# Will this change to a Trainium2 kernel pass its check?

The kernel runs 3 model parts in a row (ditxl, bertb, codegen350) on the 8 cores of one Trainium2 chip. It is written with Tile and Bass and kept as a source tree under src/, which a build step joins into one file. The check builds it, runs it in the instruction-level simulator with the race detector on, and compares the outputs with a reference. The source before the change passes.

## The change

~~~diff
--- a/src/bertb/config.py
+++ b/src/bertb/config.py
@@ -9,5 +9,5 @@
 B_V, B_O, G_A, B_A, B_DOWN, G_M, B_M, B_Q, B_K = 0, 6, 12, 18, 24, 30, 36, 42, 44
 C_GA, C_BA, C_UP, C_DOWN, ROWS = 46, 54, 62, 66, 74
 BROWS, WQKV, WO = 18, 20, 23
-WUP, WDN = (25, 26, 27, 28), (30, 31, 32, 33)
+WUP, WDN = (25, 26, 27, 28), (29, 30, 31, 32)
 
--- a/src/codegen350/config.py
+++ b/src/codegen350/config.py
@@ -5,5 +5,5 @@
 EPS = 1e-5
 PIECE = 24
 GROUP = 8
-KEYS = (34, 35, 24, 29)
+KEYS = (34, 35, 24, 33)
 
--- a/src/ditxl/down.py
+++ b/src/ditxl/down.py
@@ -2,7 +2,7 @@
 from src.common.kernel import ALU
 from src.common.stream import RING
 from src.ditxl import config as c
-BANKS = ((0, 4, 5), (1, 2, 3))
+BANKS = ((0, 4, 5), (2, 3, 1))
 SUM_BANKS = ((6, 7, 6), (1, 2, 1))
 def down(k, u, first, last_chunk):
     t, s, pe, dve = k.t, k.s, k.pe, k.dve
--- a/src/schedule.py
+++ b/src/schedule.py
@@ -75,21 +75,26 @@
     up.gelu(k, 1, 2, 3), up.gelu(k, 1, 3, 1), up.gelu(k, 1, 4, 2)
     ff.up(k), ff.residual(k)
     k.act.preload_act_table_set("natural_log_exp_and_others")
-    keys.turns(k, 3, (6, 7))
+    k.pe.wait_ge(k.s.up_act, 10)
+    down.down(k, 1, 0, 1)
+    k.pe.wait_ge(k.s.bu_act, 2)
+    down.down(k, 1, 1, 2)
     ff.down(k)
-    keys.turned(k, k.pe, 5)
     ff.ln_start(k)
-    down.down(k, 1, 0, 2)
+    k.pe.wait_ge(k.s.dn_dve, 11)
+    keys.turns(k, 3, (0, 3))
     ff.ln_end(k)
     cqkv.hand_over(k)
     k.pool.wait_ge(k.s.x_hand_c, exchange.RECV)
+    keys.turned(k, k.pe, 5)
     out.rows(k, 0)
     down.down(k, 1, 2, 7)
     rot.rotation(k, 5)
     k.pe.wait_ge(k.s.bd_act, 5)
     k.pe.wait_ge(k.s.ro_act, 1)
     keys.turns(k, 5, (6, 7, 0))
-    bout.rows(k, 3)
+    k.pe.wait_ge(k.s.cr_dve, rot.COLUMNS)
+    bout.rows(k, 5)
     keys.turned(k, k.pe, 8)
     down.residual(k, 1)
 def codegen350(k):
@@ -97,14 +102,16 @@
     down.down(k, 1, 7, 8)
     cqkv.ln_end(k)
     k.pe.wait_ge(k.s.cl_act, 2)
-    keys.turns(k, 8, (6, 7, 1))
+    k.pe.wait_ge(k.s.dn_dve, 16)
+    keys.turns(k, 8, (6, 7, 2))
+    k.pe.wait_ge(k.s.br_act, 1)
     k.pe.wait_ge(k.s.cr_dve, rot.ROT)
     k.pe.wait_ge(k.s.ro_act, 2)
     keys.turned(k, k.pe, 11)
     cqkv.products(k)
-    k.pe.wait_ge(k.s.br_act, 1)
+    keys.turns(k, 11, (6,))
+    k.pe.wait_ge(k.s.cq_dve, 3)
     down.down(k, 1, 8, 9)
-    keys.turns(k, 11, (6,))
 def codegen350_scores(k):
     k.act.preload_act_table(ACT.Gelu_apprx_tanh)
     k.pe.wait_ge(k.s.dn_dve, 18)
--- a/src/stream_order.py
+++ b/src/stream_order.py
@@ -18,11 +18,11 @@
     b.up(k, 2)
     wait(s.x_hand1, RECV)
     wait(s.op_pe, 10)
-    b.up(k, 3), g.keys(k, 3), b.down(k, 0)
+    b.up(k, 3), b.down(k, 0), b.down(k, 1)
     wait(s.x_bmix, RECV)
-    b.down(k, 1), b.down(k, 2)
+    b.down(k, 2)
     wait(s.rd_pe, 3)
-    b.down(k, 3), g.keys(k, 0)
+    b.down(k, 3), g.keys(k, 3), g.keys(k, 0)
     wait(s.bo_pe, 3)
     g.qkv(k)
     wait(s.up_pe, 10)
~~~

## Review

The diff reorders calls in src/schedule.py and moves PSUM banks for ditxl down and the keys turns. This look asks what stands around the changed hunk in src/schedule.py: which engine calls come before and after the moved down.down, keys.turns and bout.rows calls.

~~~text
$ cat -n src/schedule.py | sed -n '30,109p'
30	    mod.first_columns(k, 7)
31	    mod.apply_first(k)
32	def ditxl(k):
33	    heads.run(k)
34	    oproj.send_mix(k)
35	    mod.second_total(k, 4)
36	    own.own_rows(k, 4)
37	    bqkv.columns(k, 4)
38	    warm(k, 6, 4)
39	    oproj.project(k, 0), oproj.ln2_start(k, 0), oproj.ln2_end(k, 0), oproj.send_h2(k, 0)
40	    oproj.project(k, 1)
41	    up.up(k, 0)
42	    oproj.ln2_start(k, 1)
43	    up.up(k, 1)
44	    oproj.ln2_end(k, 1), oproj.send_h2(k, 1)
45	    k.act.preload_act_table(ACT.Gelu_apprx_tanh)
46	    up.up(k, 2)
47	    bqkv.fixed(k)
48	    down.residual(k, 0)
49	    down.down(k, 0, 0, 6)
50	    down.down(k, 0, 6, 9)
51	    down.total(k, 0, 0), bqkv.hand_over(k, 0)
52	    down.total(k, 0, 1), bqkv.hand_over(k, 1)
53	    for m in range(2):
54	        up.late(k, m, m + 1), up.gelu(k, 1, m, m + 1)
55	    k.act.preload_act_table_set("natural_log_exp_and_others")
56	def bertb(k):
57	    bqkv.products(k), bqkv.empty(k)
58	    bheads.run(k, lambda: (down.total(k, 0, 2), boproj.residual(k)))
59	    boproj.send_mix(k, 8)
60	    up.late(k, 2, 3)
61	    k.pe.wait_ge(k.s.up_act, 6)
62	    up.late(k, 3, 1)
63	    k.pe.wait_ge(k.s.at_mix, 8)
64	    keys.turns(k, 0, (0, 4, 5))
65	    keys.turned(k, k.pe, 3)
66	    boproj.project(k)
67	    k.pe.wait_ge(k.s.up_act, 7)
68	    up.late(k, 4, 2, 0, 4)
69	    boproj.ln_start(k)
70	    up.late(k, 4, 2, 4)
71	    boproj.ln_end(k)
72	    warm(k, 0, 6)
73	    rot.ranks(k), rot.masks(k)
74	    k.act.preload_act_table(ACT.Gelu_apprx_tanh)
75	    up.gelu(k, 1, 2, 3), up.gelu(k, 1, 3, 1), up.gelu(k, 1, 4, 2)
76	    ff.up(k), ff.residual(k)
77	    k.act.preload_act_table_set("natural_log_exp_and_others")
78	    keys.turns(k, 3, (6, 7))
79	    ff.down(k)
80	    keys.turned(k, k.pe, 5)
81	    ff.ln_start(k)
82	    down.down(k, 1, 0, 2)
83	    ff.ln_end(k)
84	    cqkv.hand_over(k)
85	    k.pool.wait_ge(k.s.x_hand_c, exchange.RECV)
86	    out.rows(k, 0)
87	    down.down(k, 1, 2, 7)
88	    rot.rotation(k, 5)
89	    k.pe.wait_ge(k.s.bd_act, 5)
90	    k.pe.wait_ge(k.s.ro_act, 1)
91	    keys.turns(k, 5, (6, 7, 0))
92	    bout.rows(k, 3)
93	    keys.turned(k, k.pe, 8)
94	    down.residual(k, 1)
95	def codegen350(k):
96	    cqkv.ln_start(k)
97	    down.down(k, 1, 7, 8)
98	    cqkv.ln_end(k)
99	    k.pe.wait_ge(k.s.cl_act, 2)
100	    keys.turns(k, 8, (6, 7, 1))
101	    k.pe.wait_ge(k.s.cr_dve, rot.ROT)
102	    k.pe.wait_ge(k.s.ro_act, 2)
103	    keys.turned(k, k.pe, 11)
104	    cqkv.products(k)
105	    k.pe.wait_ge(k.s.br_act, 1)
106	    down.down(k, 1, 8, 9)
107	    keys.turns(k, 11, (6,))
108	def codegen350_scores(k):
109	    k.act.preload_act_table(ACT.Gelu_apprx_tanh)
~~~

The listing is the source before the change; against it, the diff puts two early down.down chunks before ff.down on the PE queue and moves bout.rows from bank argument 3 to 5. Following the down.down name from the diff, this look asks which banks, weights and waits each chunk uses.

~~~text
$ cat -n src/ditxl/down.py | sed -n '1,80p'
1	from src.common import exchange
2	from src.common.kernel import ALU
3	from src.common.stream import RING
4	from src.ditxl import config as c
5	BANKS = ((0, 4, 5), (1, 2, 3))
6	SUM_BANKS = ((6, 7, 6), (1, 2, 1))
7	def down(k, u, first, last_chunk):
8	    t, s, pe, dve = k.t, k.s, k.pe, k.dve
9	    if first == 0:
10	        if u == 0:
11	            for i in (c.WDN, c.WDN + 1):
12	                pe.wait_ge(k.ring[i % RING], 16 * (i // RING + 1))
13	            pe.wait_ge(s.op_act, 12)
14	        else:
15	            dve.wait_ge(s.sent_ff, 3 * exchange.SENT)
16	    for m in range(first, last_chunk):
17	        if m >= 3:
18	            pe.wait_ge(s.dn_dve, 9 * u + m - 2)
19	        ps = k.bank(BANKS[u][m % 3])[:, :384]
20	        for j, n in enumerate(c.CHUNKS):
21	            if m == 0:
22	                pe.wait_ge(s.up_act, 5 * u + j + 1)
23	            mm = pe.matmul(ps, t.d_wdn[:n, j, 128 * m : 128 * m + 128], t.d_hid[:n, j, :], start=j == 0, stop=j == 4)
24	        mm.then_inc(s.dn_pe, 1)
25	        dve.wait_ge(s.dn_pe, 9 * u + m + 1)
26	        dve.tensor_copy(t.d_part[:, :, m, :], ps.rearrange("p (s l) -> p s l", s=8)).then_inc(s.dn_dve, 1)
27	        if m % 3 == 2:
28	            p = m // 3
29	            k.pool.wait_ge(s.dn_dve, 9 * u + m + 1)
30	            f = slice(m - 2, m + 1)
31	            exchange.scatter(k, (t.d_pr0, t.d_pr1)[u][:, :, f, :], t.d_part[:, :, f, :], getattr(s, f"x_ff_{u}{p}"), "R p S m l -> S p R m l", s.sent_ff)
32	def residual(k, u):
33	    t, dve = k.t, k.dve
34	    dve.tensor_tensor(t.d_r[:, u], t.d_r[:, u], t.d_mbd[:].unsqueeze(2).to_broadcast([128, c.KC, c.L]), ALU.add).then_inc(k.s.rd_dve, 1)
35	def total(k, u, p):
36	    t, s, pe, dve = k.t, k.s, k.pe, k.dve
37	    ps = k.bank(SUM_BANKS[u][p])[:, : 3 * c.L]
38	    f = slice(3 * p, 3 * p + 3)
39	    pe.wait_ge(getattr(s, f"x_ff_{u}{p}"), exchange.RECV)
40	    if u == 0:
41	        pe.wait_ge(s.up_act, 5)
42	    else:
43	        pe.wait_ge(s.dn_dve, 18)
44	    if p == 2:
45	        pe.wait_ge(s.rd_dve, 10 * u + 4)
46	    for r in range(8):
47	        mm = pe.matmul(ps, t.ident[:], (t.d_pr0, t.d_pr1)[u][:, r, f, :], start=r == 0, stop=r == 7)
48	    mm.then_inc(s.rd_pe, 1)
49	    dve.wait_ge(s.rd_pe, 3 * u + p + 1)
50	    if p == 0:
51	        dve.wait_ge(s.rd_dve, 10 * u + 1)
52	    for m in range(3):
53	        j = 3 * p + m
54	        dve.scalar_tensor_tensor(t.d_y[:, u, j, :], ps[:, c.L * m : c.L * m + c.L], t.d_mod[:, 3, j : j + 1], t.d_r[:, u, j, :], ALU.mult, ALU.add).then_inc(s.rd_dve, 1)
~~~

With u=1 the new banks are 2 for m=0, 3 for m=1, 1 for m=2, and the first three chunks have no bank wait. DVE waits for sent_ff at m=0. The next question, from ff.up and ff.down in the diff: which banks and semaphores does src/bertb/ff.py use around these chunks?

~~~text
$ cat -n src/bertb/ff.py | sed -n '1,75p'
1	from src.common.kernel import ACT, ALU
2	from src.common.norm_t import Norm, affine, center, copies, mean_pe, scaled, variance
3	from src.common.stream import RING
4	from src.bertb import config as c
5	UP, DOWN, STATS = (0, 3, 1), (4, 5), (6, 7)
6	PER = c.HC // 3
7	def up(k):
8	    t, s, pe, act = k.t, k.s, k.pe, k.act
9	    pe.wait_ge(s.rows_u, 16)
10	    at = lambda q, i: k.bank(UP[q])[:, c.L * i : c.L * i + c.L]
11	    for q in range(3):
12	        if q:
13	            pe.wait_ge(s.up_act, 7 + q)
14	        for i in range(PER):
15	            m = PER * q + i
16	            pe.matmul(at(q, i), t.b_up[:], t.ident[: c.HC, m : m + 1].to_broadcast([c.HC, c.L]), start=i == 0, stop=False, skip_group_check=True)
17	    for q in range(3):
18	        for i in range(PER):
19	            m = PER * q + i
20	            if m % 6 == 0:
21	                n = c.WUP[m // 6]
22	                w = (t.b_wup0, t.b_wup1, t.b_wup2, t.b_wup3)[m // 6]
23	                pe.wait_ge(k.ring[n % RING], 16 * (n // RING + 1))
24	            for j in range(c.KC):
25	                if m == 0:
26	                    pe.wait_ge(s.bo_dve, 7 + j)
27	                last = pe.matmul(at(q, i), w[:, j, 128 * (m % 6) : 128 * (m % 6) + 128], t.b_x1[:, j, :], start=False, stop=j == c.KC - 1, skip_group_check=True)
28	        last.then_inc(s.bu_pe, 1)
29	        act.wait_ge(s.bu_pe, q + 1)
30	        act.activation(t.b_hid[:, PER * q : PER * q + PER, :], k.bank(UP[q])[:, : PER * c.L].rearrange("p (m l) -> p m l", l=c.L), ACT.Gelu_apprx_tanh).then_inc(s.bu_act, 1)
31	def residual(k):
32	    t, s, dve = k.t, k.s, k.dve
33	    dve.wait_ge(s.bo_dve, 12)
34	    dve.tensor_tensor(t.b_x1b[:], t.b_x1[:], t.b_cols[:, c.B_DOWN : c.B_DOWN + 6].unsqueeze(2).to_broadcast([128, c.KC, c.L]), ALU.add).then_inc(s.bd_dve, 1)
35	def down(k):
36	    t, s, pe, dve = k.t, k.s, k.pe, k.dve
37	    for q in range(3):
38	        pe.wait_ge(s.bu_act, q + 1)
39	        for n in ((0, 1), (2,), (3,))[q]:
40	            n = c.WDN[n]
41	            pe.wait_ge(k.ring[n % RING], 16 * (n // RING + 1))
42	        for f in range(c.KC):
43	            out = k.bank(DOWN[f // 3])[:, c.L * (f % 3) : c.L * (f % 3) + c.L]
44	            for j in range(PER * q, PER * q + PER):
45	                w = (t.b_wdn0, t.b_wdn1, t.b_wdn2, t.b_wdn3)[j // 6]
46	                last = pe.matmul(out, w[:, j % 6, 128 * f : 128 * f + 128], t.b_hid[:, j, :], start=j == 0 and f % 3 == 0, stop=j == c.HC - 1, skip_group_check=True)
47	            if q == 2 and f % 3 == 2:
48	                last.then_inc(s.bd_pe, 1)
49	    dve.wait_ge(s.bd_dve, 1)
50	    for g in range(2):
51	        dve.wait_ge(s.bd_pe, g + 1)
52	        f = slice(3 * g, 3 * g + 3)
53	        out = k.bank(DOWN[g])[:, : 3 * c.L].rearrange("p (f l) -> p f l", l=c.L)
54	        dve.tensor_tensor(t.b_r[:, f, :], out, t.b_x1b[:, f, :], ALU.add).then_inc(s.bd_dve, 1)
55	def ln(k):
56	    t, s = k.t, k.s
57	    return Norm(t.b_r[:], t.b_rb[:], t.b_c[:], t.b_sq[:], t.b_rstd[:], t.b_t[:], t.eps5[:], c.D, STATS, (s.bd_pe, s.bd_dve, s.bd_act), {"pe": 2, "dve": 1, "act": 0})
58	def ln_start(k):
59	    m = ln(k)
60	    copies(k, m, 2), mean_pe(k, m, 2), center(k, m, 2)
61	def ln_end(k):
62	    m, t = ln(k), k.t
63	    variance(k, m, 2), scaled(k, m, 2), affine(k, m, 2, t.b_y[:], t.b_cols[:, c.G_M : c.G_M + 6], t.b_cols[:, c.B_M : c.B_M + 6])
~~~

In src/bertb/ff.py, ff.up uses banks 0, 3, 1, ff.down banks 4, 5 and the norm banks 6, 7; bank 3 is read by the gelu behind bu_act 2. Open hazards: bank 2 at m=0, the weight ring order, a DVE or PE cycle through sent_ff, the bout.rows and keys banks. What waits guard the loads in src/stream_order.py?

~~~text
$ cat -n src/stream_order.py | sed -n '1,60p'
1	from src.bertb import load as b
2	from src.codegen350 import load as g
3	from src.common.exchange import RECV
4	from src.ditxl import load as d
5	def stream(k):
6	    s, wait = k.s, k.sp.wait_ge
7	    d.first(k)
8	    d.rows(k)
9	    d.second(k)
10	    b.rows(k)
11	    b.first(k)
12	    g.rows(k)
13	    g.keys(k, 2)
14	    wait(s.x_mix0, RECV)
15	    b.up(k, 0), b.up(k, 1)
16	    wait(s.at_pv, 2)
17	    wait(s.x_h2_02, RECV)
18	    b.up(k, 2)
19	    wait(s.x_hand1, RECV)
20	    wait(s.op_pe, 10)
21	    b.up(k, 3), g.keys(k, 3), b.down(k, 0)
22	    wait(s.x_bmix, RECV)
23	    b.down(k, 1), b.down(k, 2)
24	    wait(s.rd_pe, 3)
25	    b.down(k, 3), g.keys(k, 0)
26	    wait(s.bo_pe, 3)
27	    g.qkv(k)
28	    wait(s.up_pe, 10)
29	    g.keys(k, 1)
30	    wait(s.bu_pe, 3)
31	    g.ff(k, 0)
32	    wait(s.x_hand_c, RECV)
33	    wait(s.bd_pe, 2)
34	    for i in range(4):
35	        g.values(k, i)
36	    g.ff(k, 1), g.out(k)
37	    wait(s.late_v, 96)
~~~

The new calls pass banks to keys.turns and bout.rows, and the stream loads use ring counts. From these diff names, this look asks where src names WUP, WDN, b_wup, d_part and the ring counts, with their waits.

~~~text
$ grep -rnE 'def (turns|turned|keys|rotation|rows|late)|KEYS|RING|b_wdn|b_wup|WDN|WUP|k_wk|d_part' src
src/ditxl/down.py:3:from src.common.stream import RING
src/ditxl/down.py:11:            for i in (c.WDN, c.WDN + 1):
src/ditxl/down.py:12:                pe.wait_ge(k.ring[i % RING], 16 * (i // RING + 1))
src/ditxl/down.py:26:        dve.tensor_copy(t.d_part[:, :, m, :], ps.rearrange("p (s l) -> p s l", s=8)).then_inc(s.dn_dve, 1)
src/ditxl/down.py:31:            exchange.scatter(k, (t.d_pr0, t.d_pr1)[u][:, :, f, :], t.d_part[:, :, f, :], getattr(s, f"x_ff_{u}{p}"), "R p S m l -> S p R m l", s.sent_ff)
src/ditxl/stats.py:3:from src.common.stream import RING
src/ditxl/stats.py:8:    dve.wait_ge(k.ring[i % RING], 16 * (i // RING + 1))
src/ditxl/config.py:14:X, WM1, WK, WO, WM2, XO, WUP, WDN = (0, 1, 4, 5, 6, 7), 2, 8, 9, 11, 13, 15, 16
src/ditxl/plan.py:33:def rows(at):
src/ditxl/plan.py:52:        ("d_hid", [128, 5, 384], BF, "upc", "cqkv"), ("d_part", every, BF, "dnc", "cattn"), ("d_pr1", every, BF, "oproj", "cattn"),
src/ditxl/mod.py:4:from src.common.stream import RING
src/ditxl/mod.py:25:    pe.wait_ge(k.ring[load % RING], 16 * (load // RING + 1))
src/ditxl/mod.py:31:    pe.wait_ge(k.ring[load % RING], 16 * (load // RING + 1))
src/ditxl/mod.py:37:def rows(k, ps, n, mine, out, pe_at, dve_at):
src/ditxl/own.py:2:from src.common.stream import RING
src/ditxl/own.py:8:        pe.wait_ge(k.ring[i % RING], 16 * (i // RING + 1))
src/ditxl/up.py:3:from src.common.stream import RING
src/ditxl/up.py:9:        pe.wait_ge(k.ring[c.WUP % RING], 16 * (c.WUP // RING + 1))
src/ditxl/up.py:23:def late(k, m, bank, first=0, last_chunk=c.KC):
src/ditxl/load.py:1:from src.common.stream import RING, issue, issue_by_rank
src/ditxl/load.py:11:    k.act.wait_ge(k.ring[x % RING], 16 * (x // RING + 1))
src/ditxl/load.py:13:def late_rows(k):
src/ditxl/load.py:17:def rows(k):
src/ditxl/load.py:48:    issue(k, c.WUP, [(t.d_wup[:], kp(g("w_up"))), (t.d_wdn[:, :4, :], kp(wdn[0:512, :])), (t.d_wdn[:64, 4, :], wdn[512:576, :])])
src/ditxl/qkv.py:2:from src.common.stream import RING
src/ditxl/qkv.py:19:    pe.wait_ge(k.ring[c.WK % RING], 16 * (c.WK // RING + 1))
src/ditxl/out.py:5:def rows(k, u):
src/ditxl/oproj.py:4:from src.common.stream import RING
src/ditxl/oproj.py:30:            pe.wait_ge(k.ring[i % RING], 16 * (i // RING + 1))
src/common/stream.py:1:RING = 8
src/common/stream.py:2:NAMES = [f"stream{i}" for i in range(RING)]
src/common/stream.py:5:        if i >= RING:
src/common/stream.py:6:            k.sp.wait_ge(k.ring[i % RING], 16 * (i // RING))
src/common/stream.py:7:        k.sp.dma_start(dst, src).then_inc(k.ring[i % RING], 16)
src/common/stream.py:10:        if i >= RING:
src/common/stream.py:11:            k.sp.wait_ge(k.ring[i % RING], 16 * (i // RING))
src/common/stream.py:14:            k.sp.dma_start(dst, src).then_inc(k.ring[i % RING], 16)
src/bertb/ff.py:3:from src.common.stream import RING
src/bertb/ff.py:21:                n = c.WUP[m // 6]
src/bertb/ff.py:22:                w = (t.b_wup0, t.b_wup1, t.b_wup2, t.b_wup3)[m // 6]
(69 lines in all)
~~~

The ring numbers fit the new order: WUP 25 to 28, WDN 29 to 32, KEYS 33 and 34, if each takes one number. The b.down(k, 1) load now precedes wait x_bmix, so its memory may hold live data. Where does src place b_wdn1 and its neighbours?

~~~text
$ grep -rnE 'b_wdn|b_wup|c_keys|c_k[0-9]|b_hid|Region|region|offset' src
src/common/arena.py:27:    return SimpleNamespace(**{n: nc.alloc_sbuf_tensor_at(n, list(s), d, offset=BASE + o) for n, s, d, o, _, _ in plan})
src/plan.py:50:SCORES = NOT_FIRST | {"c_k0", "c_k1", "c_k2", "c_k3", "c_qbd", "c_hT", "c_wup", "c_nm", "b_cols", "ident", "d_pr1", "d_mod", "d_r", "d_y", "d_out"}
src/build.py:89:            self.edits.append((n.lineno, n.col_offset, n.end_col_offset, new))
src/build.py:95:                self.edit(n.lineno, n.col_offset, n.id, new)
src/build.py:103:                        self.edits.append((a.lineno, a.col_offset, a.end_col_offset, f"{a.name} as {self.prefix}{short}"))
src/build.py:105:                        self.edits.append((a.lineno, a.col_offset, a.end_col_offset, f"{a.name}, {short} as {self.prefix}{short}"))
src/build.py:108:            self.edits.append((n.lineno, n.col_offset, n.end_col_offset, "global " + ", ".join(self.prefix + x for x in n.names)))
src/build.py:112:            self.edit(n.lineno, line.index(n.name.encode(), line.index(b"class " if isinstance(n, ast.ClassDef) else b"def ", n.col_offset) + 4), n.name, self.prefix + n.name)
src/bertb/ff.py:22:                w = (t.b_wup0, t.b_wup1, t.b_wup2, t.b_wup3)[m // 6]
src/bertb/ff.py:30:        act.activation(t.b_hid[:, PER * q : PER * q + PER, :], k.bank(UP[q])[:, : PER * c.L].rearrange("p (m l) -> p m l", l=c.L), ACT.Gelu_apprx_tanh).then_inc(s.bu_act, 1)
src/bertb/ff.py:45:                w = (t.b_wdn0, t.b_wdn1, t.b_wdn2, t.b_wdn3)[j // 6]
src/bertb/ff.py:46:                last = pe.matmul(out, w[:, j % 6, 128 * f : 128 * f + 128], t.b_hid[:, j, :], start=j == 0 and f % 3 == 0, stop=j == c.HC - 1, skip_group_check=True)
src/bertb/plan.py:12:        ("b_wup0", UP, BF, "load", "bup"), ("b_wup1", UP, BF, "load", "bup"),
src/bertb/plan.py:15:    return run(at, ("b_wup2", UP, BF, "oproj", "bup"), ("b_wup3", UP, BF, "oproj", "bup"), ("b_wdn0", DN, BF, "oproj", "bdn"))
src/bertb/plan.py:17:    return run(at, ("b_wdn3", DN, BF, "bqkv", "bdn"))
src/bertb/plan.py:19:    return run(at, ("b_wdn1", DN, BF, "upc", "bdn"), ("b_wdn2", DN, BF, "upc", "bdn"), ("b_out", [L, D], BF, "bout", "bout"))
src/bertb/plan.py:21:    return run(at, ("b_hid", [128, HC, L], BF, "bup", "bdn"), ("b_x1b", [128, KC, L], F32, "bup", "bdn"))
src/bertb/load.py:25:    up, dn = (t.b_wup0, t.b_wup1, t.b_wup2, t.b_wup3)[i], (t.b_wdn0, t.b_wdn1, t.b_wdn2, t.b_wdn3)[i]
src/codegen350/load.py:11:    issue(k, c.KEYS[i], [piece(k, "k_past", i, (k.t.c_k0, k.t.c_k1, k.t.c_k2, k.t.c_k3)[i])])
src/codegen350/keys.py:7:    return (t.c_k0, t.c_k1, t.c_k2, t.c_k3)[b // c.PIECE], b % c.PIECE
~~~

src/bertb/plan.py gives b_wdn1 and b_wdn2 in one run from stage upc and b_wdn3 from stage bqkv. The offsets of these runs were not printed. This look asks, over src/plan.py, where the runs start.

~~~text
$ grep -rnE 'plan\.|run\(|BF,|F32,|F8|return |def |STAGES|at\b|= \[?[0-9(]' src/plan.py
6:BF, F32 = mybir.dt.bfloat16, mybir.dt.float32
8:CONST, at = run(
10:    ("ident", [128, 128], BF, f, z), ("ones", [128, 128], BF, f, z), ("ident_f", [128, 128], F32, f, z), ("eps6", [128, 1], F32, f, z), ("eps5", [128, 1], F32, f, z),
12:D_COLS, at = d.columns(at)
13:B_COLS, at = b.columns(at)
14:C_CONSTS, EARLY_AT = c.consts(at)
16:D_FF, b_ff_at = d.ff(EARLY_AT)
17:B_FF, k0_at = b.ff(b_ff_at)
18:K0, k0_end = c.key(k0_at, 0, "oproj")
22:C_WEIGHTS, weights_end = c.weights(b_ff_at)
24:ff_at = MIDDLE_AT + 20736
27:V3, _ = c.values(b_ff_at + 18432, 3)
29:B_OVER_UP, k1_at = b.over_up(ff_at)
30:K1, k1_end = c.key(k1_at, 1, "bup")
33:B_FIRST, k2_at = b.first(FIRST_AT)
36:K2, k3_at = c.key(k2_at, 2, "load")
37:K3, end = c.key(k3_at, 3, "load")
41:assert received_end <= EARLY_AT + 2 * 6912 and k0_end <= MIDDLE_AT and weights_end <= k0_at and over_wo_end <= ff_at and k1_end <= ff_at + 10368
42:assert c_acts_end <= k2_at and acts_end <= FIRST_AT, (c_acts_end - k2_at, acts_end - FIRST_AT)
43:assert FREE >= 0, FREE
~~~

The offsets of the runs decide which tiles b_wdn1 overlays. This look asks for the ditxl tile layout in src/ditxl/plan.py, the file that printed d_hid, d_part and d_pr1 with their stages.

~~~text
$ cat -n src/ditxl/plan.py | sed -n '1,75p'
1	from concourse import mybir
2	from src.common.arena import run
3	from src.ditxl.config import D, E, KC, L, M1, M2, NT, ROWS, T
4	BF, F32 = mybir.dt.bfloat16, mybir.dt.float32
5	def columns(at):
6	    col = [128, KC]
7	    return run(
8	        at,
9	        ("d_rows", [ROWS, 128], BF, "load", "ln1"), ("d_cols", [128, ROWS], F32, "ln1", "cattn"), ("d_bm", [128, M2], F32, "ln1", "attn"),
10	        ("d_rows1", [M1, 128], BF, "load", "ln1"), ("d_b1", [128, M1], F32, "ln1", "ln1"), ("d_cond", [2, 128], BF, "load", "ln1"), ("d_cc", [128, 2], F32, "ln1", "ln1"),
11	        ("d_th", [128, 2], F32, "ln1", "ln1"), ("d_half", [128, 2], F32, "ln1", "ln1"), ("d_silu", [128, 2], BF, "ln1", "attn"),
12	        ("d_m1", [128, M1], F32, "ln1", "ln1"), ("d_m1r", [M1, 128], F32, "ln1", "ln1"),
13	        ("d_sh1", col, F32, "ln1", "qkv"), ("d_sc1", col, F32, "ln1", "qkv"),
14	        ("d_m2", [128, M2], F32, "qkv", "attn"), ("d_m2r", [M2, 128], F32, "qkv", "attn"),
15	        ("d_mod", [128, 4, KC], F32, "attn", "cattn"), ("d_mbo", col, F32, "attn", "oproj"), ("d_mbd", col, F32, "attn", "cattn"),
16	        ("d_st", [128, NT, 3, 6], F32, "ln1", "ln1"), ("d_mv", [128, NT, 2], F32, "ln1", "ln1"), ("d_rs", [128, NT], F32, "ln1", "ln1"),
17	        ("d_nmax", [128, 2 * NT], BF, "attn", "attn"), ("d_rec", [128, NT, 1], F32, "attn", "attn"),
18	    )
19	def early(at):
20	    x, at = run(at, ("d_x", [128, NT, D], BF, "load", "ln1"), ("d_xh", [128, 3, D], BF, "ln1", "ln1"))
21	    p, _ = run(x[0][3], ("d_pT", [128, 2, NT, T], BF, "attn", "attn"))
22	    qk, _ = run(x[0][3], ("d_qk", [128, NT, 288], BF, "qkv", "qkv"))
23	    xt, at = run(at, ("d_xT", [128, KC, T], BF, "ln1", "ln1"), ("d_wm1", [128, 128 * M1], BF, "load", "ln1"), ("d_wm1b", [16, 128 * M1], BF, "load", "ln1"))
24	    w, _ = run(xt[0][3], ("d_wm2", [128, 128 * M2], BF, "qkv", "attn"), ("d_wm2b", [16, 128 * M2], BF, "qkv", "attn"))
25	    rest, at = run(
26	        at,
27	        ("d_hT", [128, KC, T], BF, "ln1", "qkv"), ("d_wqkv", [128, 3, KC, 144], BF, "load", "qkv"),
28	        *((f"d_{n}T{h}", [128, T], BF, "load", "attn") for n in "qk" for h in range(2)), ("d_vA", [128, NT, 2, E + 1], BF, "load", "attn"),
29	    )
30	    return x + p + qk + xt + w + rest, at
31	def middle(at):
32	    return run(at, ("d_wo", [128, KC, D], BF, "load", "oproj"), ("d_wup", [128, KC, 576], BF, "load", "boproj"), ("d_wdn", [128, 5, D], BF, "load", "cqkv"))
33	def rows(at):
34	    ch, f = [128, 2, KC, L], "oproj"
35	    first, mid = run(
36	        at,
37	        ("d_mix", [128, NT, 144], BF, "attn", "attn"), ("d_mr", [L, 2, 8, 144], BF, "load", f), ("d_xo", [2 * L, D], BF, "load", f),
38	        ("d_xb", ch, F32, "attn", f), ("d_mT", ch, BF, f, f), ("d_rb", ch, BF, f, f), ("d_c", ch, BF, f, f),
39	        ("d_sq", ch, BF, f, f), ("d_rstd", [128, 2, L], F32, f, f), ("d_t", ch, BF, f, f),
40	    )
41	    blocks, _ = run(mid, ("d_m1a", [M1, 8, 128], F32, "load", "ln1"), ("d_m2a", [M2, 8, 128], F32, "load", "attn"))
42	    last, end = run(
43	        mid,
44	        ("d_h2", ch, BF, f, "upn"), ("d_out", [L, 2, D], BF, "upn", "cattn"), ("d_r", ch, F32, f, "cattn"), ("d_y", ch, BF, "dnc", "cattn"),
45	    )
46	    return first + blocks + last, end
47	def ff(at):
48	    every = [128, 8, KC, L]
49	    return run(
50	        at,
51	        ("d_h2a0", every, BF, "oproj", "upn"), ("d_pr0", every, BF, "oproj", "upn"), ("d_h2a1", every, BF, "oproj", "boproj"),
52	        ("d_hid", [128, 5, 384], BF, "upc", "cqkv"), ("d_part", every, BF, "dnc", "cattn"), ("d_pr1", every, BF, "oproj", "cattn"),
53	    )
~~~

src/plan.py sets ff_at to MIDDLE_AT + 20736, and ditxl/plan.py runs d_h2a0, d_pr0, d_h2a1, d_hid from one start. The grep hid the base of the b_wdn1 run. This look asks which base each run takes, lines 1 to 60.

~~~text
$ cat -n src/plan.py | sed -n '1,60p'
1	from concourse import mybir
2	from src.common.arena import BASE, END, run
3	from src.bertb import plan as b
4	from src.codegen350 import plan as c
5	from src.ditxl import plan as d
6	BF, F32 = mybir.dt.bfloat16, mybir.dt.float32
7	f, z = "load", "cout"
8	CONST, at = run(
9	    0,
10	    ("ident", [128, 128], BF, f, z), ("ones", [128, 128], BF, f, z), ("ident_f", [128, 128], F32, f, z), ("eps6", [128, 1], F32, f, z), ("eps5", [128, 1], F32, f, z),
11	)
12	D_COLS, at = d.columns(at)
13	B_COLS, at = b.columns(at)
14	C_CONSTS, EARLY_AT = c.consts(at)
15	EARLY, MIDDLE_AT = d.early(EARLY_AT)
16	D_FF, b_ff_at = d.ff(EARLY_AT)
17	B_FF, k0_at = b.ff(b_ff_at)
18	K0, k0_end = c.key(k0_at, 0, "oproj")
19	B_ROUND0, round0_end = b.over_round0(EARLY_AT)
20	C_RECEIVED, received_end = c.received(round0_end)
21	C_WO, _ = c.wo(EARLY_AT)
22	C_WEIGHTS, weights_end = c.weights(b_ff_at)
23	MIDDLE, ROWS_AT = d.middle(MIDDLE_AT)
24	ff_at = MIDDLE_AT + 20736
25	B_OVER_WO, over_wo_end = b.over_wo(MIDDLE_AT)
26	V012, _ = c.values(MIDDLE_AT, 0, 1, 2)
27	V3, _ = c.values(b_ff_at + 18432, 3)
28	C_VALUES = C_RECEIVED + V012 + V3 + C_WO
29	B_OVER_UP, k1_at = b.over_up(ff_at)
30	K1, k1_end = c.key(k1_at, 1, "bup")
31	ROWS, FIRST_AT = d.rows(ROWS_AT)
32	B_ACTS, acts_end = b.acts(ROWS_AT)
33	B_FIRST, k2_at = b.first(FIRST_AT)
34	C_WQKV, _ = c.wqkv(FIRST_AT)
35	C_ACTS, c_acts_end = c.acts(FIRST_AT + 13824)
36	K2, k3_at = c.key(k2_at, 2, "load")
37	K3, end = c.key(k3_at, 3, "load")
38	PLAN = CONST + D_COLS + B_COLS + C_CONSTS + EARLY + D_FF + B_FF + C_VALUES + C_WEIGHTS + MIDDLE + B_ROUND0 + B_OVER_WO + B_OVER_UP
39	PLAN += C_WQKV + ROWS + B_ACTS + B_FIRST + C_ACTS + K0 + K1 + K2 + K3
40	FREE = END - BASE - end
41	assert received_end <= EARLY_AT + 2 * 6912 and k0_end <= MIDDLE_AT and weights_end <= k0_at and over_wo_end <= ff_at and k1_end <= ff_at + 10368
42	assert c_acts_end <= k2_at and acts_end <= FIRST_AT, (c_acts_end - k2_at, acts_end - FIRST_AT)
43	assert FREE >= 0, FREE
44	LOADED = {"late_f": {"c_wdn"}, "late_v": {"c_v0", "c_v1", "c_v2", "c_v3", "c_wo"}}
45	LATE = LOADED["late_f"] | LOADED["late_v"]
46	NEW = {"c_nmax", "c_mrow", "c_ps", "c_dd", "c_u", "c_mix", "c_part"}
47	SUM = {"c_part", "c_pr", "c_blk", "c_y", "ident"}
48	NOT_FIRST = {"c_sb", "c_hid"}
49	FIRST = {n for n, *_ in PLAN} - LATE - NEW - NOT_FIRST - SUM | {"ident"}
50	SCORES = NOT_FIRST | {"c_k0", "c_k1", "c_k2", "c_k3", "c_qbd", "c_hT", "c_wup", "c_nm", "b_cols", "ident", "d_pr1", "d_mod", "d_r", "d_y", "d_out"}
51	SECOND = NEW | LATE | {"c_sb", "c_nm", "c_p", "c_xm", "c_z", "c_v", "c_hid", "c_hrow", "c_fr", "c_bdn", "ones", "ident"}
~~~

The sizes of the bertb runs and the names of their functions were printed in part. This look asks in src/bertb/plan.py how large the tiles before b_wdn1 are and which function holds the run.

~~~text
$ cat -n src/bertb/plan.py | sed -n '1,60p'
1	from concourse import mybir
2	from src.common.arena import run
3	from src.bertb.config import D, E, FF, HC, KC, L, NT, ROWS, T
4	BF, F32 = mybir.dt.bfloat16, mybir.dt.float32
5	def columns(at):
6	    return run(at, ("b_rows", [ROWS, 128], BF, "load", "qkv"), ("b_cols", [128, ROWS], F32, "qkv", "cout"), ("b_up", [HC, 128], BF, "load", "bup"))
7	UP, DN = [128, KC, 768], [128, 6, D]
8	def first(at):
9	    return run(
10	        at,
11	        ("b_wqkv", [128, 3, KC, 128], BF, "load", "bqkv"), ("b_wo", [128, KC, D], BF, "load", "boproj"), ("b_pT", [128, 2, NT, T], BF, "battn", "battn"),
12	        ("b_wup0", UP, BF, "load", "bup"), ("b_wup1", UP, BF, "load", "bup"),
13	    )
14	def ff(at):
15	    return run(at, ("b_wup2", UP, BF, "oproj", "bup"), ("b_wup3", UP, BF, "oproj", "bup"), ("b_wdn0", DN, BF, "oproj", "bdn"))
16	def over_round0(at):
17	    return run(at, ("b_wdn3", DN, BF, "bqkv", "bdn"))
18	def over_wo(at):
19	    return run(at, ("b_wdn1", DN, BF, "upc", "bdn"), ("b_wdn2", DN, BF, "upc", "bdn"), ("b_out", [L, D], BF, "bout", "bout"))
20	def over_up(at):
21	    return run(at, ("b_hid", [128, HC, L], BF, "bup", "bdn"), ("b_x1b", [128, KC, L], F32, "bup", "bdn"))
22	def acts(at):
23	    ch = [128, KC, L]
24	    return run(
25	        at,
26	        ("b_xa", [128, 8, KC, L], BF, "upc", "bqkv"),
27	        *((f"b_{n}{h}", [128, T], BF, "upc", "battn") for n in ("qT", "kT") for h in range(2)),
28	        ("b_vT", [128, T], BF, "bqkv", "bqkv"), ("b_vA", [128, NT, 2, E + 1], BF, "upc", "battn"),
29	        ("b_nmax", [128, 2 * NT], BF, "battn", "battn"), ("b_rec", [128, NT, 1], F32, "battn", "battn"),
30	        ("b_mix", [128, NT, 128], BF, "battn", "battn"), ("b_mr", [L, 8, 128], BF, "upc", "boproj"), ("b_mT", ch, BF, "boproj", "boproj"),
31	        ("b_xb", ch, F32, "bqkv", "boproj"), ("b_r", ch, F32, "boproj", "bdn"), ("b_rb", ch, BF, "boproj", "bdn"), ("b_c", ch, BF, "boproj", "bdn"),
32	        ("b_sq", ch, BF, "boproj", "bdn"), ("b_rstd", [128, L], F32, "boproj", "bdn"), ("b_t", ch, BF, "boproj", "bdn"),
33	        ("b_x1", ch, BF, "boproj", "bdn"), ("b_y", ch, BF, "bdn", "bout"),
34	    )
~~~

The run over_wo starts at MIDDLE_AT, where d_wo lies, so b_wdn1 shares bytes with d_wo, guarded by op_pe 10. Open are that count, and the banks of turns, rotation, bout.rows and products. Which lines in src/codegen350 name these banks and counters?

~~~text
$ grep -rnE 'k\.bank\(.*|^(BANK|UP|QKV|STATS|PS|COLUMNS|ROT|.*BANKS?) ?=|^[A-Z, ]*(COLUMNS|ROT|STATS)[A-Z, ]*=|s\.(op_pe|cr_dve|cq_dve|br_act)\b' src/codegen350
src/codegen350/ff.py:7:    ps = k.bank(HID)[:, : 4 * c.B].rearrange("p (m b) -> p m b", m=4)
src/codegen350/ff.py:17:    ps = k.bank(HID)[:, : 4 * c.B].rearrange("p (m b) -> p m b", m=4)
src/codegen350/ff.py:25:        o, at = k.bank(SHARE[a])[: c.B, :], slice(512 * a, 512 * a + 512)
src/codegen350/ff.py:30:    o, at = k.bank(SHARE[a])[: c.B, :], slice(512 * a, 512 * a + 512)
src/codegen350/ff.py:38:        o, at = k.bank(SHARE[a])[: c.B, :], slice(512 * a, 512 * a + 512)
src/codegen350/ff.py:43:    act.copy(t.c_part[:, :512], k.bank(SHARE[0])[: c.B, :]).then_inc(s.cf_act, 1)
src/codegen350/ff.py:45:    dve.tensor_copy(t.c_part[:, 512:], k.bank(SHARE[1])[: c.B, :]).then_inc(s.cf_dve, 1)
src/codegen350/ff.py:51:    ps = k.bank(SUM)[: c.B, :128]
src/codegen350/scores.py:6:    return k.bank(bank)[:, : 4 * c.B].rearrange("p (i b) -> p i b", i=4)
src/codegen350/scores.py:10:    pe.wait_ge(s.cq_dve, 3)
src/codegen350/scores.py:20:    tp = k.bank(TURN, dt=BF)[: c.B, :256].rearrange("b (r n) -> b r n", r=2)
src/codegen350/scores.py:21:    own = k.bank(SELF)[: c.B, :2]
src/codegen350/scores.py:23:    pe.wait_ge(s.cq_dve, 4)
src/codegen350/scores.py:34:    row = k.bank(ROW)[0:1, : 2 * c.B].rearrange("p (h b) -> p h b", h=2)
src/codegen350/scores.py:43:    ps, sp = four(k, S), k.bank(SP)[:, : 2 * c.B]
src/codegen350/scores.py:57:    den = k.bank(DEN)[:, : 2 * c.B].rearrange("p (h b) -> p h b", h=2)
src/codegen350/rot.py:7:        dve.memset(t.c_first[:], one).then_inc(s.cr_dve, 1)
src/codegen350/rot.py:8:        dve.memset(t.c_fr[:], one).then_inc(s.cr_dve, 1)
src/codegen350/rot.py:15:        dve.memset(out, value).then_inc(s.cr_dve, 1)
src/codegen350/rot.py:19:    dve.wait_ge(s.cr_dve, 10)
src/codegen350/rot.py:23:            dve.tensor_copy(t.c_row[:, 0, at], t.c_cs[:, 0, :]).then_inc(s.cr_dve, 1)
src/codegen350/rot.py:24:            dve.tensor_scalar(t.c_row[:, 1, at], t.c_cs[:, 1, :], -1.0 if odd else 1.0, None, ALU.mult).then_inc(s.cr_dve, 1)
src/codegen350/rot.py:25:    pe.wait_ge(s.cr_dve, 18)
src/codegen350/rot.py:26:    ps = k.bank(bank)[:, 0:2]
src/codegen350/rot.py:32:    dve.tensor_copy(t.c_csc[:], ps).then_inc(s.cr_dve, 1)
src/codegen350/rot.py:33:    dve.tensor_copy(t.c_swap[:, :, 0], pairs[:, :, 1]).then_inc(s.cr_dve, 1)
src/codegen350/rot.py:34:    dve.tensor_copy(t.c_swap[:, :, 1], pairs[:, :, 0]).then_inc(s.cr_dve, 1)
src/codegen350/rot.py:35:    dve.wait_ge(s.cr_dve, 21)
src/codegen350/rot.py:36:    dve.tensor_scalar(t.c_swap[:], t.c_swap[:], t.c_csc[:, 1:2], None, ALU.mult).then_inc(s.cr_dve, 1)
src/codegen350/rot.py:37:    dve.wait_ge(s.cr_dve, 22)
src/codegen350/rot.py:39:    dve.scalar_tensor_tensor(t.c_rot[:], t.ident[:], t.c_csc[:, 0:1], swapped, ALU.mult, ALU.add).then_inc(s.cr_dve, 1)
src/codegen350/rot.py:40:    dve.wait_ge(s.cr_dve, 23)
src/codegen350/rot.py:43:        dve.tensor_copy(t.c_rot4[:, i, 64 * r : 64 * r + 64], t.c_rot[:, 64 * h : 64 * h + 64]).then_inc(s.cr_dve, 1)
src/codegen350/rot.py:44:    dve.memset(t.c_p[:], 0.0).then_inc(s.cr_dve, 1)
src/codegen350/rot.py:45:COLUMNS, ROT = 19, 28
src/codegen350/qkv.py:5:BANKS = {"q": 0, "k": 4, "v": 5, "qr": 1, "kr": 2}
src/codegen350/qkv.py:6:STATS = (6, 7)
src/codegen350/qkv.py:29:        ps = k.bank(BANKS[n])[:, : c.B]
src/codegen350/qkv.py:39:        act.copy(t.c_v[:, h, :], k.bank(BANKS["v"])[64 * h : 64 * h + 64, : c.B]).then_inc(s.cq_act, 1)
src/codegen350/qkv.py:40:    qr = k.bank(BANKS["qr"])[:, : 4 * c.B].rearrange("p (i b) -> p i b", i=4)
(49 lines in all)
~~~

The count op_pe 10 and the bank uses of bout.rows and out.rows decide two open hazards. Which lines of src name op_pe, br_act or rows?

~~~text
$ grep -rnE 'op_pe|t\.d_wo\b|br_act|br_pe|cr_dve|def project|def rows|^KC|, KC,|(out|row|rot|oproj).*k\.bank' src
src/ditxl/config.py:2:KC = 9
src/ditxl/plan.py:3:from src.ditxl.config import D, E, KC, L, M1, M2, NT, ROWS, T
src/ditxl/plan.py:23:    xt, at = run(at, ("d_xT", [128, KC, T], BF, "ln1", "ln1"), ("d_wm1", [128, 128 * M1], BF, "load", "ln1"), ("d_wm1b", [16, 128 * M1], BF, "load", "ln1"))
src/ditxl/plan.py:27:        ("d_hT", [128, KC, T], BF, "ln1", "qkv"), ("d_wqkv", [128, 3, KC, 144], BF, "load", "qkv"),
src/ditxl/plan.py:32:    return run(at, ("d_wo", [128, KC, D], BF, "load", "oproj"), ("d_wup", [128, KC, 576], BF, "load", "boproj"), ("d_wdn", [128, 5, D], BF, "load", "cqkv"))
src/ditxl/plan.py:33:def rows(at):
src/ditxl/plan.py:34:    ch, f = [128, 2, KC, L], "oproj"
src/ditxl/plan.py:48:    every = [128, 8, KC, L]
src/ditxl/mod.py:37:def rows(k, ps, n, mine, out, pe_at, dve_at):
src/ditxl/mod.py:86:    rows(k, k.bank(bank), c.M2, t.d_m2, t.d_m2r, 4, 7)
src/ditxl/load.py:17:def rows(k):
src/ditxl/load.py:43:    issue(k, c.WO, [(t.d_wo[:, :5, :], wo[:, :5, :]), (t.d_wo[:, 5:, :], wo[:, 5:, :])])
src/ditxl/out.py:5:def rows(k, u):
src/ditxl/oproj.py:15:def project(k, u):
src/ditxl/oproj.py:24:    last.then_inc(s.op_pe, 1)
src/ditxl/oproj.py:25:    dve.wait_ge(s.op_pe, PE * u + 1)
src/ditxl/oproj.py:32:        out = k.bank(GROUP[u][g])
src/ditxl/oproj.py:36:                last = pe.matmul(out[:, c.L * m : c.L * m + c.L], t.d_wo[:, j, 128 * f : 128 * f + 128], t.d_mT[:, u, j, :], start=j == 0, stop=j == c.KC - 1)
src/ditxl/oproj.py:37:        last.then_inc(s.op_pe, 1)
src/ditxl/oproj.py:38:        dve.wait_ge(s.op_pe, PE * u + 2 + g)
src/ditxl/oproj.py:46:    return Norm(t.d_r[:, u], t.d_rb[:, u], t.d_c[:, u], t.d_sq[:, u], t.d_rstd[:, u], t.d_t[:, u], t.eps6[:], c.D, STATS[u], (s.op_pe, s.op_dve, s.op_act), base)
src/schedule.py:101:    k.pe.wait_ge(k.s.cr_dve, rot.ROT)
src/schedule.py:105:    k.pe.wait_ge(k.s.br_act, 1)
src/common/sems.py:4:    "x_mix0 x_mix1 op_pe op_dve op_act x_h2_00 x_h2_01 x_h2_02 x_h2_10 x_h2_11 x_h2_12 up_pe up_act dn_pe dn_dve "
src/common/sems.py:9:    "rows_b rows_u bc_pe bc_dve bf_dve x_hand0 x_hand1 bq_pe bq_act bq_dve x_bmix bo_pe bo_dve bo_act bu_pe bu_act bd_pe bd_dve bd_act br_pe br_act x_y1_0"
src/common/sems.py:12:    "rows_c cr_pe cr_dve ck_pe ck_act ck_dve x_hand_c cl_pe cl_dve cl_act cq_pe cq_dve cq_act cs_pe cs_dve cs_act cf_pe cf_act cf_dve x_part x_out"
src/stream_order.py:20:    wait(s.op_pe, 10)
src/bertb/ff.py:43:            out = k.bank(DOWN[f // 3])[:, c.L * (f % 3) : c.L * (f % 3) + c.L]
src/bertb/ff.py:53:        out = k.bank(DOWN[g])[:, : 3 * c.L].rearrange("p (f l) -> p f l", l=c.L)
src/bertb/config.py:2:KC, NT, L = 6, 3, 48
src/bertb/plan.py:3:from src.bertb.config import D, E, FF, HC, KC, L, NT, ROWS, T
src/bertb/plan.py:7:UP, DN = [128, KC, 768], [128, 6, D]
src/bertb/plan.py:11:        ("b_wqkv", [128, 3, KC, 128], BF, "load", "bqkv"), ("b_wo", [128, KC, D], BF, "load", "boproj"), ("b_pT", [128, 2, NT, T], BF, "battn", "battn"),
src/bertb/plan.py:21:    return run(at, ("b_hid", [128, HC, L], BF, "bup", "bdn"), ("b_x1b", [128, KC, L], F32, "bup", "bdn"))
src/bertb/plan.py:23:    ch = [128, KC, L]
src/bertb/plan.py:26:        ("b_xa", [128, 8, KC, L], BF, "upc", "bqkv"),
src/bertb/load.py:4:def rows(k):
src/bertb/out.py:4:def rows(k, bank):
src/bertb/out.py:10:    last.then_inc(s.br_pe, 1)
src/bertb/out.py:11:    act.wait_ge(s.br_pe, 1)
(68 lines in all)
~~~

The greps showed COLUMNS 19, ROT 28, the products banks q 0, k 4, v 5, qr 1, kr 2, and op_pe raised once per project group. They did not show the bank of out.rows, the PE value, the bodies of keys.turns and products, or what meets cq_dve 3. Does the changed kernel pass with those open points weighed as small?

## Verdict

1. The change moves loads, ditxl down chunks, key turns and bout.rows.
2. Memory: b_wdn1 lies over d_wo (src/plan.py 25, both from MIDDLE_AT). Its load loses x_bmix but follows op_pe 10 (stream_order 20), likely the last group of project(k, 1); PE was not read. b_wdn2 keeps x_bmix, b_wdn3 keeps rd_pe 3.
3. Ring: the order gives WDN 29 to 32 and keys 33, equal to the new constants. The load of keys 3 now waits for x_bmix and rd_pe 3, both raised ahead of turns 3; no cycle seen.
4. Banks: m=0 takes bank 2 after up_act 10, the gelu of late(4, 2). m=1 takes bank 3 after bu_act 2. m=2 takes bank 1 behind bu_act 3 in ff.down. Turns 3 in (0, 3) follow dn_dve 11 = 9 + 2, and turned 5 precedes m=4 in bank 3.
5. bout.rows in bank 5 follows cr_dve 19, the copy at rot.py 32; products reuse bank 5 after br_act 1. Turns 8 in bank 2 follow dn_dve 16 = 9 + 7, the copy of m=6.
6. The heaviest risk is m=8 in bank 1 after qr. It is guarded by cq_dve 3, whose increments were not read; scores.py 10 waits for the same count. That guard is open, likely sound. The bank of out.rows is open too; ro_act 1 before turns 5 suggests 6, 7 or 0. The kernel likely passes.

Forecast: passes.

## The check

~~~text
tile_stack_ditxl_bertb_codegen350.py: 43 modules, 1849 lines
Relative error of output 0 in the simulator: 2.491e-03
Relative error of output 1 in the simulator: 5.698e-03
Relative error of output 2 in the simulator: 7.306e-03
1 passed
~~~

## What the pass rests on

The check passed with three outputs in tolerance, so the banks given to the early chunks are ordered, though a pass does not say by what. The lines read show bank 3 going from the second gelu of ff.up to chunk m=1. Does the race detector object when the wait on bu_act between them is gone?

In src/schedule.py the PE waits for bu_act 2 before down.down(k, 1, 1, 2). Chunk m=1 now writes bank 3 (BANKS[1][1]), which the gelu of q=1 in src/bertb/ff.py line 30 reads on ACT before raising bu_act to 2. For u=1, chunk m=1 has no PE wait in src/ditxl/down.py (the dn_dve wait starts at m=3, the up_act waits belong to m=0), and the first bu_act wait of ff.down comes later on the PE. The up_act 10 wait is met by gelus issued before that read. Without the wait, nothing orders the PE write after the ACT read of bank 3.

~~~diff
--- a/src/schedule.py
+++ b/src/schedule.py
@@ -77,7 +77,6 @@
     k.act.preload_act_table_set("natural_log_exp_and_others")
     k.pe.wait_ge(k.s.up_act, 10)
     down.down(k, 1, 0, 1)
-    k.pe.wait_ge(k.s.bu_act, 2)
     down.down(k, 1, 1, 2)
     ff.down(k)
     ff.ln_start(k)
~~~

Data race: the race detector should report RaceCondition on PSUM bank 3, between the PE matmul of ditxl chunk m=1 in src/ditxl/down.py line 23 and the ACT gelu read in src/bertb/ff.py line 30.

~~~text
tile_stack_ditxl_bertb_codegen350.py: 43 modules, 1848 lines
E   concourse.bass_interp.WorkerRaceCondition: Worker process crashed during simulation: 1 (exit code 1), 2 (exit code 1), 3 (exit code 1), 4 (exit code 1), 5 (exit code 1), 6 (exit code 1), 7 (exit code 1), 8 (exit code 1)
E   Worker 1 raised bass_rust.PsumBankConflict: PSUM bank conflict (core 0): PE WRITE(banks) and the earlier Activation READ(banks) both use PSUM bank 3, partitions 0-31, and nothing orders them: the earlier instruction is Activation instruction #84 and engine PE is only synchronized with Activation instructions through #82. Two engines may not access one 2048-byte PSUM bank within the same 32-partition quadrant at the same time, reads included and whether or not their bytes overlap (here partitions 0-127 on Activation and 0-127 on PE): the bank is one single-ported RAM per partition and the hardware does not arbitrate. On trn2 the NEFF runs to completion and NRT reports TRAINIUM_NC_ERROR_TYPE_PSUM_COLLISION (NRT_EXEC_COMPLETED_WITH_ERR, code 1004), a colliding read can return corrupted data and a colliding Activation or DVE write is mostly dropped; measured for every pairing of a PE write, an Activation read or write and a DVE read or write in one block, clean across quadrants and across banks. Order the two with a semaphore wait, or put them on different banks. (neuron-cc's schedul
E   Prior Instruction I-3758 : ACT Activation wait:S[bu_pe]>=2 out=[dt.bfloat16@timed_kernel/b_hid_177_set+384:[[1152, 128], [1, 384]]] in=[dt.float32@banks_set+1536:[[4096, 128], [1, 384]], 0, 1, 0] func=ActivationFunctionType.Gelu_apprx_tanh  update:S[bu_act]++1 layer=timed_kernel
E   Current Instruction I-3827 :  PE Matmult out=[dt.float32@banks_set+1536:[[4096, 128], [1, 384]]] in=[dt.bfloat16@timed_kernel/d_hid_156_set:[[1920, 128], [1, 384]], dt.bfloat16@timed_kernel/d_wdn_172_set+128:[[5760, 128], [1, 128]]] start_tensor_calc=True stop_tensor_calc=False tile_size=(128, 128) tile_position=(0, 0)  layer=timed_kernel
E   Prior READ AP: PhysicalAccessPattern(ap=[[4096, 128], [1, 384]], offset=1536, dtype=dt.float32, dynamic_ap_info=None, memref='banks', memsetref='banks_set', shape_register=None, bass_ap=None)
E   Current WRITE AP: PhysicalAccessPattern(ap=[[4096, 128], [1, 384]], offset=1536, dtype=dt.float32, dynamic_ap_info=None, memref='banks', memsetref='banks_set', shape_register=None, bass_ap=None)
E   Prior Instruction Traceback:
E     File "test_sim_stack_ditxl_bertb_codegen350.py", line 1161, in test_tile_stack_ditxl_bertb_codegen350
E       _rtest()
E     File "test_sim_stack_ditxl_bertb_codegen350.py", line 867, in test_tile_stack_ditxl_bertb_codegen350
E       _ret = tile_stack_ditxl_bertb_codegen350_kernel(tc, ins, outs)
E     File "src/main.py:27, in tile_stack_ditxl_bertb_codegen350_kernel
E       schedule__program(k)
E     File "src/schedule.py:152, in schedule__program
E       schedule__bertb(k)
E     File "src/schedule.py:76, in schedule__bertb
E       bertb_ff__up(k), bertb_ff__residual(k)
E     File "src/bertb/ff.py:30, in bertb_ff__up
E       act.activation(t.b_hid[:, bertb_ff__PER * q : bertb_ff__PER * q + bertb_ff__PER, :], k.bank(bertb_ff__UP[q])[:, : bertb_ff__PER * bertb_config__L].rearrange("p (m l) -> p m l", l=bertb_config__L), common_kernel__ACT.Gelu_apprx_tanh).then_inc(s.bu_act, 1)
E   Current Instruction Traceback:
E     File "test_sim_stack_ditxl_bertb_codegen350.py", line 1161, in test_tile_stack_ditxl_bertb_codegen350
E       _rtest()
E     File "test_sim_stack_ditxl_bertb_codegen350.py", line 867, in test_tile_stack_ditxl_bertb_codegen350
E       _ret = tile_stack_ditxl_bertb_codegen350_kernel(tc, ins, outs)
E     File "src/main.py:27, in tile_stack_ditxl_bertb_codegen350_kernel
E       schedule__program(k)
E     File "src/schedule.py:152, in schedule__program
E       schedule__bertb(k)
E     File "src/schedule.py:80, in schedule__bertb
E       ditxl_down__down(k, 1, 1, 2)
E     File "src/ditxl/down.py:23, in ditxl_down__down
E       mm = pe.matmul(ps, t.d_wdn[:n, j, 128 * m : 128 * m + 128], t.d_hid[:n, j, :], start=j == 0, stop=j == 4)
E   (The other workers' errors are in this exception's `raised`, and on stderr.)
1 failed
~~~

## Why

In src/schedule.py the PE waits for bu_act 2 before down.down(k, 1, 1, 2). Chunk m=1 writes PSUM bank 3, which the q=1 gelu of ff.up (src/bertb/ff.py line 30) reads on ACT before raising bu_act to 2. With that wait removed, the run failed with PsumBankConflict on this pair: the matmul of src/ditxl/down.py line 23 and that gelu. The runs do not isolate the other guards, such as up_act 10 for bank 2, dn_dve 11 and 16, cq_dve 3, or the new load order.

Where a ditxl down chunk of u=1 wrote a bank that a gelu of ff.up had read, the kernel held with a PE wait for that gelu's bu_act count in between, and failed when that wait was removed for bank 3.

Read before the verdict: src/schedule.py:30-109, src/ditxl/down.py:1-80, src/bertb/ff.py:1-75, src/stream_order.py:1-60, src/ditxl/plan.py:1-75, src/plan.py:1-60, src/bertb/plan.py:1-60.
